# Will this change to a Trainium2 kernel pass its check?

The kernel runs 3 model parts in a row (fnetb, mingru, cerebras) on the 8 cores of one Trainium2 chip. It is written with Tile and Bass and kept as a source tree under src/, which a build step joins into one file. The check builds it, runs it in the instruction-level simulator with the race detector on, and compares the outputs with a reference. The source before the change passes.

## The change

~~~diff
--- a/src/cerebras/block.py
+++ b/src/cerebras/block.py
@@ -11,8 +11,8 @@
     env.put(hidden=hidden)
 def down(env):
     nc, take = env.nc, env.arena.take
-    hidden, w_down, x2 = env.get("hidden", "cerebras_w_down", "x2")
-    partial, parts, y = take("cerebras.partial"), take("cerebras.parts"), take("cerebras.y")
+    hidden, w_down = env.get("hidden", "cerebras_w_down")
+    partial, parts = take("cerebras.partial"), take("cerebras.parts")
     with env.exchange.open(parts[:]) as port:
         for c in range(3):
             cols = slice(c * 512, (c + 1) * 512)
@@ -20,8 +20,11 @@
             accumulate(env, ps[:], [(hidden[:, f, :], w_down[f][:, cols]) for f in range(HIDDEN_BLOCKS)])
             nc.vector.tensor_copy(partial[:, cols], ps[:]) if c % 2 else nc.scalar.activation(partial[:, cols], ps[:], ACT.Copy)
         port.all_to_all(partial[:])
+    env.put(parts=parts)
+def finish(env):
+    parts, x2, y = env.get("parts"), env.get("x2"), env.arena.take("cerebras.y")
     ps = env.arena.bank("sum", 0, [COLS])
     accumulate(env, ps[:], [(env.consts.ident[:], parts[:, r, :]) for r in range(CORES)])
-    nc.vector.tensor_tensor(y[:], ps[:], x2[:], ALU.add)
+    env.nc.vector.tensor_tensor(y[:], ps[:], x2[:], ALU.add)
     env.put(y2=y)
 
--- a/src/cerebras/norms.py
+++ b/src/cerebras/norms.py
@@ -1,7 +1,7 @@
 from concourse import bass
-from src.cerebras.config import BLOCKS, EPS
-from src.common.env import ALU, P
-from src.common.norms import center, mean_and_rstd
+from src.cerebras.config import BLOCKS, COLS, EPS
+from src.common.env import ALU, F32, P
+from src.common.norms import center, inverse_root, mean_and_rstd
 from src.common.turns import turn_out
 def clear_slots(env):
     h = env.arena.take("cerebras.h")
@@ -20,12 +20,14 @@
     own = h[:, 0, :, bass.ds(c.parity(nc.vector) * 64, 64)].rearrange("p m (g c) -> p m g c", g=4)
     nc.vector.tensor_copy(slots, own)
 def norm_m(env):
-    take = env.arena.take
-    x = env.get("all_x2")[:].rearrange("p r n -> p (r n)")
-    normed, h = take("cerebras.normed_m"), take("cerebras.h_m")
-    cols = [slice(i * 384, (i + 1) * 384) for i in range(4)]
-    moments, rstd = mean_and_rstd(env, [x[:, c] for c in cols], EPS, mark="x2")
-    center(env, [normed[:, c] for c in cols], [x[:, c] for c in cols], moments, rstd)
+    nc, take = env.nc, env.arena.take
+    all_x2, normed, h = env.get("all_x2"), take("cerebras.normed_m"), take("cerebras.h_m")
+    moments = env.arena.small("moments", [2])
+    env.marks.set("x2", nc.vector.bn_aggr(moments[:], all_x2[:, :, COLS:].bitcast(F32)))
+    rstd = inverse_root(env, moments[:, 1:2], EPS)
+    pairs = [slice(i, i + 2) for i in range(0, 8, 2)]
+    outs = [normed[:, p.start * COLS : p.stop * COLS].rearrange("p (r n) -> p r n", r=2) for p in pairs]
+    center(env, outs, [all_x2[:, p, :COLS] for p in pairs], moments, rstd)
     turn_out(env, normed[:], [h[:, m, :] for m in range(BLOCKS)], 0, "cerebras_g_m", "cerebras_b_m")
     env.put(cerebras_h_m=h)
 
--- a/src/cerebras/out_proj.py
+++ b/src/cerebras/out_proj.py
@@ -1,6 +1,6 @@
 from concourse import bass
 from src.cerebras.config import COLS, HEADS
-from src.common.env import ALU, P
+from src.common.env import ALU, F32, P
 from src.common.products import accumulate, add_rows
 def out_proj(env):
     nc, take = env.nc, env.arena.take
@@ -12,7 +12,8 @@
         accumulate(env, ps[:], [(heads[:, h * P : (h + 1) * P], w_o[:, h, :]) for h in range(HEADS)])
         add_rows(env, ps[:], env.consts.row("cerebras_b_o"))
         own = x[:, bass.ds((env.consts.number(nc.vector) % 4) * COLS, COLS)]
-        env.marks.set("mix", nc.vector.tensor_tensor(short[:], ps[:], own, ALU.add))
+        nc.vector.tensor_tensor(short[:, :COLS], ps[:], own, ALU.add)
+        nc.vector.bn_stats(short[:, COLS:].bitcast(F32), short[:, :COLS])
         port.all_gather(short[:])
         nc.vector.tensor_tensor(x2[:], ps[:], own, ALU.add)
         nc.gpsimd.tensor_tensor(x2[:], x2[:], env.get("bias_down")[:], ALU.add)
--- a/src/cerebras/plan.py
+++ b/src/cerebras/plan.py
@@ -1,5 +1,6 @@
 from src.cerebras.config import BLOCKS, COLS, CORE_HIDDEN, HALF_WIDTH, HIDDEN_BLOCKS, WIDTH
 from src.common.env import BF16, F32
+STATS = 12
 PLAN = {
     "keys_full": ("key", 0, [128, 128], BF16),
     "keys_shared": ("key", 32768, [64, 128], BF16),
@@ -30,13 +31,13 @@
     "mix_turned": ("act", 14848, [COLS], BF16),
     "all_mix": ("act", 15360, [8, COLS], BF16),
     "x2": ("act", 18432, [COLS], F32),
-    "x2_short": ("act", 19200, [COLS], BF16),
-    "all_x2": ("act", 19584, [8, COLS], BF16),
-    "normed_m": ("act", 22656, [WIDTH], BF16),
+    "x2_short": ("act", 19200, [COLS + STATS], BF16),
+    "all_x2": ("act", 19616, [8, COLS + STATS], BF16),
+    "normed_m": ("act", 22912, [WIDTH], BF16),
     "h_m": ("act", 6144, [BLOCKS, 128], BF16),
     "hidden": ("act", 9216, [HIDDEN_BLOCKS, 128], BF16),
     "parts": ("act", 10752, [8, COLS], BF16),
-    "partial": ("act", 25728, [WIDTH], BF16),
+    "partial": ("act", 26112, [WIDTH], BF16),
     "y": ("act", 3456, [COLS], BF16),
     "box": ("act", 19584, [8, COLS], BF16),
     "bias_down": ("const", 6720, [COLS], F32),
--- a/src/common/consts.py
+++ b/src/common/consts.py
@@ -10,16 +10,18 @@
     "ones": ("const", 768, [P], BF16),
     "place_row": ("const", 1024, [9], F32),
     "columns_0": ("const", 1088, [count(COLUMNS[: CUTS[1]])], F32),
-    "columns_1": ("const", 1184, [count(COLUMNS[CUTS[1] :])], F32),
+    "columns_1": ("const", 1184, [count(COLUMNS[CUTS[1] : CUTS[2]])], F32),
+    "columns_2": ("const", 1280, [count(COLUMNS[CUTS[2] :])], F32),
     "rows": ("const", 1536, [sum(n for _, n in ROWS)], BF16),
     "minus_half": ("const", 7520, [1], F32),
     "place_short": ("const", 7552, [9], BF16),
     "place": ("const", 7584, [9], F32),
     "column_rows_0": ("act", 6144, [P * count(COLUMNS[: CUTS[1]])], BF16),
-    "column_rows_1": ("wb", 16384, [P * count(COLUMNS[CUTS[1] :])], BF16),
+    "column_rows_1": ("act", 18432, [P * count(COLUMNS[CUTS[1] : CUTS[2]])], BF16),
+    "column_rows_2": ("wb", 16384, [P * count(COLUMNS[CUTS[2] :])], BF16),
     "heads": ("act", 29440, [P], BF16),
     "zeros": ("zero", 0, [192], BF16),
-    "early_rows": ("act", 12288, [sum(n for _, n in EARLY_ROWS)], BF16),
+    "early_rows": ("wb", 30208, [sum(n for _, n in EARLY_ROWS)], BF16),
 }
 def place_table():
     rows = []
--- a/src/common/exchange.py
+++ b/src/common/exchange.py
@@ -70,7 +70,8 @@
         dsts = [bass.Dst(self.dst, rid=p.peer_routing_id, pnc=p.peer_pid, write_sem=self.arrived.sem) for p in peers]
         return bass.RemoteDMATransfer(dma_engine_mask=engines, srcs=[src], dsts=dsts)
     def all_gather(self, src):
-        self.receive(self.cc.remote_dma_broadcast_einops(self.dst, src, remote_sem=self.arrived, repeat="R p f -> S p R f"))
+        dst, src = self.dst.bitcast(mybir.dt.int16), src.bitcast(mybir.dt.int16)
+        self.receive(self.cc.remote_dma_broadcast_einops(dst, src, remote_sem=self.arrived, repeat="R p f -> S p R f"))
     def all_to_all(self, src):
         total = self.cc.remote_dma_broadcast_einops(self.dst, src, remote_sem=self.arrived, rearrange="R p (S f) -> S p R f")
         self.receive(total)
--- a/src/common/norms.py
+++ b/src/common/norms.py
@@ -6,13 +6,11 @@
     nc.vector.tensor_scalar(rstd[:], square, eps, None, ALU.add)
     nc.gpsimd.tensor_tensor(rstd[:], rstd[:], env.consts.minus_half[:], ALU.pow)
     return rstd
-def mean_and_rstd(env, chunks, eps, mark=None):
+def mean_and_rstd(env, chunks, eps):
     nc, arena = env.nc, env.arena
     stats = arena.small("stats", [len(chunks), 6])
     for i, chunk in enumerate(chunks):
-        first = nc.vector.bn_stats(stats[:, i, :], chunk)
-        if mark and i == 0:
-            env.marks.set(mark, first)
+        nc.vector.bn_stats(stats[:, i, :], chunk)
     moments = arena.small("moments", [2])
     nc.vector.bn_aggr(moments[:], stats[:])
     return moments, inverse_root(env, moments[:, 1:2], eps)
@@ -25,11 +23,13 @@
             nc.scalar.activation(out, chunk, ACT.Identity, bias=shift[:], scale=rstd[:])
         else:
             nc.vector.tensor_scalar(out, chunk, moments[:, 0:1], rstd[:], ALU.subtract, ALU.mult)
-def rms_columns(env, row, normed, out, gain, bank, eps):
+def rms_columns(env, row, normed, out, gain, bank, eps, meanwhile=None):
     nc = env.nc
     width = row.shape[1]
     total = env.arena.small("squares", [1])
     nc.scalar.activation(normed, row, ACT.Square, scale=float(width) ** -0.5, accum_out=total[:])
+    if meanwhile:
+        meanwhile(env)
     rstd = inverse_root(env, total[:], eps)
     nc.vector.tensor_scalar(normed, row, rstd[:], None, ALU.mult)
     turn_out(env, normed, out, bank, gain)
--- a/src/common/vectors.py
+++ b/src/common/vectors.py
@@ -12,15 +12,15 @@
 )
 HEADS = ("cerebras_b_q", "cerebras_b_k")
 EARLY_ROWS = (("fnetb_g_b0", 768), ("fnetb_b_b0", 768))
-CUTS = (0, 3, len(COLUMNS))
+CUTS = (0, 3, 7, len(COLUMNS))
 def count(columns):
     return sum(n for _, n in columns)
 def load_vectors(env, engine):
     ins, take = env.ins, env.arena.take
     where, loads, tiles = {}, [], []
     wide = [(name, n * P) for name, n in COLUMNS]
-    for tile, names in (("const.column_rows_0", wide[: CUTS[1]]), ("const.early_rows", EARLY_ROWS), ("const.column_rows_1", wide[CUTS[1] :]),
-                        ("const.rows", ROWS)):
+    parts = [(f"const.column_rows_{i}", wide[CUTS[i] : CUTS[i + 1]]) for i in range(3)]
+    for tile, names in (*parts[:2], ("const.early_rows", EARLY_ROWS), parts[2], ("const.rows", ROWS)):
         tile = take(tile, parts=1)
         tiles.append(tile)
         at = 0
--- a/src/fnetb/norm_a.py
+++ b/src/fnetb/norm_a.py
@@ -10,6 +10,7 @@
         moments, rstd = mean_and_rstd(env, x, EPS)
         center(env, [normed[:, c * CHUNK : (c + 1) * CHUNK] for c in range(2)], x, moments, rstd)
         keep_columns(env)
+        keep_columns(env)
         outs = [x1[:, OWN, m * P : (m + 1) * P] for m in range(BLOCKS)]
         turn_out(env, normed[:], outs, 0, "fnetb_g_a0", "fnetb_b_a0")
         port.go(port.swap(x1[:, OWN, :]))
--- a/src/mingru/loads.py
+++ b/src/mingru/loads.py
@@ -5,8 +5,8 @@
     load_named(env, ("w_f", "w_f"), ("w_u", "w_u"))
 def load_side_and_out(env):
     load_named(env, ("w_y", "w_y"), ("w_o", "w_o"))
-def load_gate_up(env):
-    load_named(env, ("w_gate", "w_mgate"), ("w_up", "w_mup"))
-def load_down(env):
-    load_named(env, ("w_down", "w_mdown"))
+def load_gate(env):
+    load_named(env, ("w_gate", "w_mgate"))
+def load_up_and_down(env):
+    load_named(env, ("w_up", "w_mup"), ("w_down", "w_mdown"))
 
--- a/src/mingru/norms.py
+++ b/src/mingru/norms.py
@@ -3,19 +3,20 @@
 from src.common.norms import rms_columns
 from src.common.outputs import make_box
 from src.mingru.config import BLOCKS, EPS
-def norm(env, row, normed, h, gain, box=None):
+def norm(env, row, normed, h, gain, meanwhile, box=None):
     h = env.arena.take(h)
     with env.exchange.open(h[:, OTHER, :], box) as port:
         outs = [h[:, OWN, m * P : (m + 1) * P] for m in range(BLOCKS)]
-        rms_columns(env, row[:], env.arena.take(normed)[:], outs, gain, 0, EPS)
+        rms_columns(env, row[:], env.arena.take(normed)[:], outs, gain, 0, EPS, meanwhile)
         moves = [port.swap(h[:, OWN, :])]
         if box is not None:
             moves.append(port.to_box(env.get("y0")[:]))
         port.go(*moves)
         port.receive(16)
     return h
-def norm_a(env):
-    env.put(mingru_h=norm(env, env.get("y0"), "mingru.normed", "mingru.h", "mingru_g_a"))
-def norm_m(env):
-    env.put(mingru_h_m=norm(env, env.get("mingru_x1"), "mingru.normed_m", "mingru.h_m", "mingru_g_m", make_box(env, 0)))
+def norm_a(env, meanwhile):
+    env.put(mingru_h=norm(env, env.get("y0"), "mingru.normed", "mingru.h", "mingru_g_a", meanwhile))
+def norm_m(env, meanwhile):
+    row = env.get("mingru_x1")
+    env.put(mingru_h_m=norm(env, row, "mingru.normed_m", "mingru.h_m", "mingru_g_m", meanwhile, make_box(env, 0)))
 
--- a/src/mingru/recurrence.py
+++ b/src/mingru/recurrence.py
@@ -46,8 +46,7 @@
     side, local, prefix = env.get("side", "local", "prefix")
     for c in range(INNER_BLOCKS):
         nc.vector.tensor_tensor(prefix[:, c], prefix[:, c], side[:, c], ALU.mult)
-        engine = nc.gpsimd if c % 2 else nc.vector
-        engine.tensor_tensor(local[:, c], local[:, c], side[:, c], ALU.mult)
+        nc.gpsimd.tensor_tensor(local[:, c], local[:, c], side[:, c], ALU.mult)
 def finish_scans(env):
     local, prefix, start = env.get("local", "prefix", "start")
     trail = env.arena.take("mingru.trail")
--- a/src/schedule.py
+++ b/src/schedule.py
@@ -33,8 +33,8 @@
     return lambda env: env.stream.hold(mark)
 def table(function):
     return lambda env: load_table(env, function)
-def warm(products):
-    return lambda env: warm_up(env, products)
+def warm(products, bank=7):
+    return lambda env: warm_up(env, products, bank)
 STAGES = (
     ("f.load", fnetb_loads.load_transform),
     ("short", lambda env: env.stream.shorten()),
@@ -48,54 +48,57 @@
     ("c.load", keys_in(0, 2)),
     ("m.load", mingru_loads.load_side_and_out),
     ("c.load", keys_in(2, 4)),
-    ("m.load", mingru_loads.load_gate_up),
+    ("m.load", mingru_loads.load_gate),
     ("c.load", keys_in(4, 7)),
-    ("m.load", mingru_loads.load_down),
+    ("c.load", values_in(6, 9)),
+    ("m.load", mingru_loads.load_up_and_down),
     ("f.columns", lambda env: spread_columns(env, 7, 0)),
-    ("f.rows", fnetb_loads.spread_rows),
+    ("f.columns", lambda env: spread_columns(env, 6, 1)),
+    ("warm", warm(10, 1)),
     ("f.norm_a", norm_a),
     ("table", table(ACT.Gelu_apprx_tanh)),
     ("c.bias", cerebras_loads.pick_biases),
     ("m.place", lambda env: env.consts.spread_place(7)),
     ("f.up", fnetb_block.up),
     ("f.down", fnetb_block.down),
+    ("f.rows", fnetb_loads.spread_rows),
     ("table", table(ACT.Silu)),
-    ("c.keys", keys_turned(0, "aaa")),
-    ("f.columns", lambda env: spread_columns(env, 7, 1)),
+    ("c.keys", keys_turned(0, "aa")),
+    ("f.columns", lambda env: spread_columns(env, 7, 2)),
     ("f.norm_b", norm_b),
+    ("warm", warm(12, 1)),
     ("f.columns", keep_columns),
-    ("m.norm_a", mingru_norms.norm_a),
+    ("m.norm_a", lambda env: mingru_norms.norm_a(env, None)),
     ("m.scans", local_scans),
     ("m.share_ends", share_ends),
     ("m.side", side_branch),
     ("m.weigh", weigh_scans),
-    ("c.keys", keys_turned(3, "aaaaaa")),
+    ("c.keys", keys_turned(2, "aaaa")),
+    ("warm", warm(12, 1)),
     ("m.start", start_states),
+    ("c.load", keys_in(7, 8)),
     ("hold", hold("ends")),
-    ("c.load", keys_in(7, 8)),
     ("c.load", cerebras_loads.load_q),
     ("m.finish", finish_scans),
     ("m.out", out_proj),
     ("hold", hold("m.theirs")),
     ("c.load", cerebras_loads.load_kv),
     ("c.load", cerebras_loads.load_up),
-    ("c.keys", keys_turned(9, "aaaaa")),
-    ("m.norm_m", mingru_norms.norm_m),
+    ("m.norm_m", lambda env: mingru_norms.norm_m(env, keys_turned(6, "aaa"))),
     ("c.load", keys_in(11, 12)),
     ("c.load", keys_in(8, 11)),
-    ("c.load", values_in(0, 5)),
-    ("c.load", values_in(6, 7)),
+    ("c.load", values_in(0, 4)),
     ("m.gate_up", mingru_block.gate_up),
     ("c.clear", clear_spread),
     ("m.down", mingru_block.down),
     ("c.clear", cerebras_norms.clear_slots),
-    ("c.keys", keys_turned(14, "adadad")),
+    ("c.keys", keys_turned(9, "adadadada")),
     ("c.hand_over", hand_over),
-    ("c.keys", keys_turned(20, "adad")),
+    ("c.keys", keys_turned(18, "adadad")),
+    ("warm", warm(24)),
     ("c.norm_a", cerebras_norms.norm_a),
     ("hold", hold("x")),
-    ("c.load", values_in(7, 9)),
-    ("c.load", values_in(5, 6)),
+    ("c.load", values_in(4, 6)),
     ("c.load", values_in(9, 12)),
     ("c.load", cerebras_loads.load_out),
     ("c.query", query_and_key),
@@ -114,9 +117,9 @@
     ("c.mix", lambda env: weighted_sum(env, 1)),
     ("c.mix", mix),
     ("c.bias", cerebras_loads.spread_bias_down),
-    ("warm", warm(16)),
+    ("warm", warm(28)),
     ("c.out", cerebras_out),
-    ("warm", warm(24)),
+    ("warm", warm(50)),
     ("c.norm_m", cerebras_norms.norm_m),
     ("hold", hold("x2")),
     ("c.load", cerebras_loads.load_down),
@@ -124,6 +127,8 @@
     ("m.store", lambda env: store_tokens(env, 1, env.get("y1")[:])),
     ("c.up", cerebras_block.up),
     ("c.down", cerebras_block.down),
+    ("warm", warm(16)),
+    ("c.sum", cerebras_block.finish),
     ("c.store", lambda env: store_columns(env, 2, env.get("y2")[:], env.arena.take("cerebras.box"))),
 )
 def run(env):
~~~

## Review

The diff moves const.early_rows from act 12288 to wb 30208, splits column_rows into three tiles (act 6144, act 18432, wb 16384), and shifts f.rows after f.down in src/schedule.py. Starting from the hunk in src/common/consts.py: into which bytes do columns_1 and columns_2 go, and how large are they beside const.rows at 1536?

~~~text
$ cat -n src/common/consts.py | sed -n '1,75p'
1	import numpy as np
2	from concourse import bass
3	from concourse.masks import make_identity
4	from src.common.env import BF16, CORES, F32, P
5	from src.common.vectors import COLUMNS, CUTS, EARLY_ROWS, ROWS, count, load_vectors
6	BEFORE, NOT_BEFORE, ODD, EVEN = 0, 3, 6, 7
7	PLAN = {
8	    "ident": ("const", 0, [P], BF16),
9	    "ident32": ("const", 256, [P], F32),
10	    "ones": ("const", 768, [P], BF16),
11	    "place_row": ("const", 1024, [9], F32),
12	    "columns_0": ("const", 1088, [count(COLUMNS[: CUTS[1]])], F32),
13	    "columns_1": ("const", 1184, [count(COLUMNS[CUTS[1] :])], F32),
14	    "rows": ("const", 1536, [sum(n for _, n in ROWS)], BF16),
15	    "minus_half": ("const", 7520, [1], F32),
16	    "place_short": ("const", 7552, [9], BF16),
17	    "place": ("const", 7584, [9], F32),
18	    "column_rows_0": ("act", 6144, [P * count(COLUMNS[: CUTS[1]])], BF16),
19	    "column_rows_1": ("wb", 16384, [P * count(COLUMNS[CUTS[1] :])], BF16),
20	    "heads": ("act", 29440, [P], BF16),
21	    "zeros": ("zero", 0, [192], BF16),
22	    "early_rows": ("act", 12288, [sum(n for _, n in EARLY_ROWS)], BF16),
23	}
24	def place_table():
25	    rows = []
26	    for c in range(CORES):
27	        before = [float(q < c // 2) for q in range(3)]
28	        rows.append([*before, *(1.0 - b for b in before), float(c % 2), float(1 - c % 2), float(c % 2)])
29	    return np.array(rows, np.float32)
30	class Consts:
31	    def __init__(self, env):
32	        nc, arena = env.nc, env.arena
33	        self.env = env
34	        self.numbers = {engine: engine.partition_id() for engine in (nc.sync, nc.scalar, nc.vector)}
35	        self.ident32 = arena.take("const.ident32")
36	        make_identity(nc, self.ident32[:])
37	        self.ident = arena.take("const.ident")
38	        nc.vector.tensor_copy(self.ident[:], self.ident32[:])
39	        self.ones = arena.take("const.ones", parts=1)
40	        nc.vector.memset(self.ones[:], 1.0)
41	        self.minus_half = arena.take("const.minus_half")
42	        nc.vector.memset(self.minus_half[:], -0.5)
43	        self.load_place()
44	        self.vectors = load_vectors(env, nc.scalar)
45	        self.zeros = arena.take("const.zeros")
46	        nc.gpsimd.memset(self.zeros[:], 0.0)
47	    def column(self, name, block=0, n=1):
48	        columns, first, size = self.vectors.where[name]
49	        assert block + n <= size
50	        return columns[:, first + block : first + block + n]
51	    def row(self, name, first=0, n=None):
52	        rows, start, size = self.vectors.where[name]
53	        n = size - first if n is None else n
54	        return rows[:, start + first : start + first + n]
55	    def number(self, engine):
56	        return self.numbers[engine]
57	    def parity(self, engine):
58	        return self.number(engine) % 2
59	    def load_place(self):
60	        env = self.env
61	        table = env.nc.inline_tensor(place_table(), name="places")
62	        number = self.number(env.nc.scalar)
63	        self.x_own = env.arena.take("fnetb.x_own")
64	        self.place_row = env.arena.take("const.place_row", parts=1)
65	        sem = env.tc.alloc_semaphore("place")
66	        with env.tc.tile_critical(done={(sem, 32): [self.place_row[:], self.x_own[:]]}):
67	            env.nc.scalar.dma_start(out=self.x_own[:], in_=env.ins["fnetb_x"][bass.ds(number * P, P), :]).then_inc(sem, 16)
68	            env.nc.scalar.dma_start(out=self.place_row[:], in_=table[bass.ds(number, 1), :]).then_inc(sem, 16)
69	    def spread_place(self, bank):
70	        nc, arena = self.env.nc, self.env.arena
71	        short = arena.take("const.place_short", parts=1)
72	        nc.vector.tensor_copy(short[:], self.place_row[:])
73	        ps = arena.bank("place", bank, [9])
74	        nc.tensor.matmul(ps[:], self.ones[:], short[:], start=True, stop=True)
75	        self.place = arena.take("const.place")
~~~

The diff changes CUTS to (0, 3, 7, len(COLUMNS)) in src/common/vectors.py and loads the parts in a new order. From that hunk: what are the names and counts in COLUMNS, so that each columns tile and column_rows tile gets a size, and how does spread_columns use the parts, the bank and the index?

~~~text
$ cat -n src/common/vectors.py | sed -n '1,75p'
1	from types import SimpleNamespace
2	from src.common.env import ACT, BF16, P
3	from src.common.products import every
4	COLUMNS = (
5	    ("fnetb_g_a0", 6), ("fnetb_b_a0", 6), ("fnetb_b_m0up", 12),
6	    ("mingru_g_a", 6), ("mingru_b_u", 6), ("mingru_b_f", 6), ("mingru_g_m", 6),
7	    ("cerebras_g_a", 12), ("cerebras_b_a", 12),
8	    ("cerebras_g_m", 12), ("cerebras_b_m", 12), ("cerebras_b_up", 6),
9	)
10	ROWS = (
11	    ("fnetb_b_m0down", 768), ("mingru_b_o", 768), ("cerebras_b_o", 192), ("cerebras_b_v", 384), ("cerebras_b_down", 192),
12	)
13	HEADS = ("cerebras_b_q", "cerebras_b_k")
14	EARLY_ROWS = (("fnetb_g_b0", 768), ("fnetb_b_b0", 768))
15	CUTS = (0, 3, len(COLUMNS))
16	def count(columns):
17	    return sum(n for _, n in columns)
18	def load_vectors(env, engine):
19	    ins, take = env.ins, env.arena.take
20	    where, loads, tiles = {}, [], []
21	    wide = [(name, n * P) for name, n in COLUMNS]
22	    for tile, names in (("const.column_rows_0", wide[: CUTS[1]]), ("const.early_rows", EARLY_ROWS), ("const.column_rows_1", wide[CUTS[1] :]),
23	                        ("const.rows", ROWS)):
24	        tile = take(tile, parts=1)
25	        tiles.append(tile)
26	        at = 0
27	        for name, n in names:
28	            loads.append((tile[:, at : at + n], ins[name].rearrange("(o n) -> o n", o=1)))
29	            where[name] = (tile, at, n)
30	            at += n
31	    heads = take("const.heads", parts=6)
32	    loads += [(heads[3 * i : 3 * i + 3, :], ins[name].rearrange("(h e) -> h e", e=P)) for i, name in enumerate(HEADS)]
33	    sem = env.tc.alloc_semaphore("vectors")
34	    with env.tc.tile_critical(done={(sem, 16 * len(loads)): [tile[:] for tile in (*tiles, heads)]}):
35	        for out, in_ in loads:
36	            engine.dma_start(out=out, in_=in_).then_inc(sem, 16)
37	    return SimpleNamespace(where=where, heads=heads, waiting=[])
38	def spread_columns(env, bank, part):
39	    v = env.consts.vectors
40	    first, last = CUTS[part : part + 2]
41	    sums = env.arena.bank("columns", bank, [count(COLUMNS[first:last])])
42	    tile = env.arena.take(f"const.columns_{part}")
43	    v.waiting.append((tile, sums))
44	    at = 0
45	    for name, n in COLUMNS[first:last]:
46	        row, begin, size = v.where[name]
47	        for k in range(n):
48	            env.nc.tensor.matmul(sums[:, at + k : at + k + 1], row[:, begin:][:, every(n, k, 0, size)], env.consts.ones[:, :1],
49	                                 start=True, stop=True)
50	        v.where[name] = (tile, at, n)
51	        at += n
52	def keep_columns(env):
53	    tile, sums = env.consts.vectors.waiting.pop(0)
54	    env.nc.vector.tensor_copy(tile[:], sums[:])
55	def turn_heads(env, bank):
56	    turned = env.arena.bank("heads", bank, [2, 3], dtype=BF16)
57	    env.nc.tensor.transpose(turned[:].rearrange("p v h -> p (v h)"), env.consts.vectors.heads[:], env.consts.ident[:6, :6])
58	    return turned
59	def spread_row(env, name, out, bank):
60	    nc = env.nc
61	    n = out.shape[1]
62	    step = 384 if n % 384 == 0 else n
63	    for first in range(0, n, step):
64	        ps = env.arena.bank("spread_row", bank, [step])
65	        nc.tensor.matmul(ps[:], env.consts.ones[:], env.consts.row(name, first, step), start=True, stop=True)
66	        nc.scalar.activation(out[:, first : first + step], ps[:], ACT.Copy)
~~~

Counts show columns_1 ends at 1184 + 24*4 = 1280, columns_2 at 1280 + 54*4 = 1496, below rows; column_rows_1 fills act 18432 to 18432 + 24*128*2 = 24576, column_rows_2 wb 16384 to 30208, early_rows wb 30208 to 33280. Memory overlap, waits and queue blocking stay open. From the fnetb hunk and the PLAN naming: which fnetb tiles lie in act 18432-24576 or wb 30208-33280?

~~~text
$ cat -n src/fnetb/plan.py | sed -n '1,50p'
1	from src.common.env import BF16, F32
2	from src.fnetb.config import BLOCKS, HALF_HIDDEN, HIDDEN_BLOCKS, TIME_BLOCKS, TOKENS, WIDTH
3	PLAN = {
4	    "x": ("key", 0, [2, WIDTH], BF16, 4),
5	    "width": ("key", 12288, [2, 2, WIDTH], BF16, 3),
6	    "time": ("key", 30720, [2, TOKENS], BF16),
7	    "turned_time": ("key", 34816, [TIME_BLOCKS, 256], BF16),
8	    "x_own": ("key", 38912, [WIDTH], BF16),
9	    "mixed": ("key", 40448, [BLOCKS, 256], BF16),
10	    "w_up": ("val", 0, [2, HALF_HIDDEN], BF16, BLOCKS // 2),
11	    "w_down": ("val", 18432, [4, WIDTH], BF16, HIDDEN_BLOCKS // 4),
12	    "normed": ("act", 0, [WIDTH], BF16),
13	    "x1": ("act", 3072, [2, WIDTH], BF16),
14	    "hidden": ("act", 6144, [HIDDEN_BLOCKS, 2, 128], BF16),
15	    "mine": ("act", 12288, [WIDTH], BF16),
16	    "theirs": ("act", 15360, [WIDTH], BF16),
17	    "sum": ("act", 18432, [WIDTH], F32),
18	    "gain": ("act", 24576, [WIDTH], BF16),
19	    "bias": ("act", 26112, [WIDTH], BF16),
20	    "y": ("act", 27648, [WIDTH], BF16),
21	}
~~~

The vectors code shows one tile_critical on the scalar engine filling the row tiles, and keep_columns popping a list in order. Following the tiles moved to wb by the consts hunk: which plan entries across src/ are placed in wb, at what offsets and shapes, and which file defines the arena that orders tiles sharing bytes?

~~~text
$ grep -rnE '"wb"|"wa"|class Arena|def (take|bank|small|load_named|warm_up)\b' src
src/common/arena.py:8:    "wa": (106496, 36864),
src/common/arena.py:9:    "wb": (143360, 36864),
src/common/arena.py:16:class Arena:
src/common/arena.py:29:    def take(self, name, copy=0, parts=P):
src/common/arena.py:37:    def bank(self, name, bank, shape=(512,), dtype=F32, parts=P):
src/common/arena.py:41:    def small(self, tag, shape, dtype=F32, parts=P):
src/common/tables.py:4:def warm_up(env, products, bank=7):
src/common/consts.py:19:    "column_rows_1": ("wb", 16384, [P * count(COLUMNS[CUTS[1] :])], BF16),
src/mingru/plan.py:5:    "w_f": ("wa", 0, [3, HALF_INNER], BF16, BLOCKS // 3),
src/mingru/plan.py:6:    "w_u": ("wa", 9216, [3, HALF_INNER], BF16, BLOCKS // 3),
src/mingru/plan.py:7:    "w_y": ("wa", 18432, [3, HALF_INNER], BF16, BLOCKS // 3),
src/mingru/plan.py:8:    "w_o": ("wa", 27648, [3, WIDTH], BF16, INNER_BLOCKS // 3),
src/mingru/plan.py:9:    "w_gate": ("wb", 0, [3, HALF_HIDDEN], BF16, BLOCKS // 3),
src/mingru/plan.py:10:    "w_up": ("wb", 12288, [3, HALF_HIDDEN], BF16, BLOCKS // 3),
src/mingru/plan.py:11:    "w_down": ("wb", 24576, [4, WIDTH], BF16, HIDDEN_BLOCKS // 4),
src/mingru/loads.py:1:def load_named(env, *names):
src/cerebras/plan.py:10:    "w_q": ("wa", 0, [BLOCKS, 256], BF16),
src/cerebras/plan.py:11:    "w_k": ("wa", 6144, [BLOCKS, 256], BF16),
src/cerebras/plan.py:12:    "w_v": ("wa", 12288, [BLOCKS, 256], BF16),
src/cerebras/plan.py:13:    "w_up": ("wa", 18432, [4, CORE_HIDDEN], BF16, BLOCKS // 4),
src/cerebras/plan.py:14:    "w_down": ("wa", 0, [2, WIDTH], BF16, HIDDEN_BLOCKS // 2),
src/cerebras/plan.py:15:    "spread_q": ("wb", 0, [6144], BF16),
src/cerebras/plan.py:16:    "spread_p0": ("wb", 12288, [4096], BF16),
src/cerebras/plan.py:17:    "spread_p1": ("wb", 20480, [2048], BF16),
src/cerebras/plan.py:18:    "w_o": ("wb", 24576, [BLOCKS, COLS], BF16),
~~~

Plans show fnetb.sum at act 18432 inside column_rows_1, fnetb.gain at act 24576 just past it, and mingru w_up at wb 12288 and w_down at wb 24576 over column_rows_2 and early_rows, while their m.load stages precede the readers. From load_named and env.stream in the schedule hunk: where is the stream defined, and who uses it?

~~~text
$ grep -rnE 'stream|marks\.|class .*(Stream|Marks)' src
src/main.py:8:from src.common.stream import Stream
src/main.py:21:        env.stream = Stream(env)
src/schedule.py:33:    return lambda env: env.stream.hold(mark)
src/schedule.py:40:    ("short", lambda env: env.stream.shorten()),
src/common/halves.py:21:        env.marks.set(mark, nc.gpsimd.tensor_copy(spot[:], theirs[:, 0:1]))
src/common/stream.py:4:class Stream:
src/common/stream.py:7:        self.ring = [env.tc.alloc_semaphore(f"stream_{i}") for i in range(FIRST_DEPTH)]
src/common/stream.py:23:            wait_for(self.env, section, self.holder, "the stream is held")
src/common/env.py:13:        self.arena = self.consts = self.exchange = self.stream = None
src/common/exchange.py:22:                                    sems=len(written), stream=f"turn_{self.turn % 2}") as cc:
src/common/norms.py:15:            env.marks.set(mark, first)
src/common/ordering.py:5:class Marks:
src/fnetb/block.py:14:            env.marks.set("x1", done)
src/fnetb/loads.py:4:    take, ins, stream = env.arena.take, env.ins, env.stream
src/fnetb/loads.py:6:    stream.load(time, [(time[:, i, :], ins[name][:, :]) for i, name in enumerate(("fnetb_cos_t", "fnetb_sin_t"))])
src/fnetb/loads.py:9:        stream.load(tile, [(tile[:], rows[:, 2 * i : 2 * i + 2, :])])
src/fnetb/loads.py:12:        stream.load(tile, [(tile[:, j], rows[j][:, 2 * i : 2 * i + 2, :]) for j in range(2)])
src/fnetb/loads.py:15:    env.put(fnetb_w_up=env.stream.rows("fnetb.w_up", "fnetb_w_m0up"))
src/fnetb/loads.py:17:    env.put(fnetb_w_down=env.stream.rows("fnetb.w_down", "fnetb_w_m0down"))
src/fnetb/norm_b.py:9:    env.marks.set("f.sums", add_halves(env, own, theirs, total))
src/mingru/chain.py:31:    env.marks.set("ends", nc.vector.tensor_tensor(a[:], product, before, ALU.mult))
src/mingru/block.py:18:            env.marks.set("h_m", gated)
src/mingru/block.py:29:    env.marks.set("y1", add_halves(env, own, x1, y))
src/mingru/recurrence.py:32:                env.marks.set("h", gated)
src/mingru/out_proj.py:13:    env.marks.set("m.sums", add_halves(env, own, theirs, x1))
src/mingru/loads.py:3:        env.put(**{f"mingru_{name}": env.stream.rows(f"mingru.{name}", f"mingru_{source}")})
src/cerebras/cache.py:23:        env.stream.load(tile, [(tile[s * 32 : (s + 1) * 32].rearrange("p g j e -> p g (j e)"), rows[s]) for s in range(4)])
src/cerebras/cache.py:36:        env.stream.load(tile, pieces)
src/cerebras/out_proj.py:15:        env.marks.set("mix", nc.vector.tensor_tensor(short[:], ps[:], own, ALU.add))
src/cerebras/loads.py:8:    env.stream.load(tile, [(tile[:, :, :P], rows[:, :, full]), (tile[:, :, P:], rows[:, :, P : 2 * P])])
src/cerebras/loads.py:17:    env.stream.load(tile, [(tile[:], env.ins["cerebras_w_o"].rearrange("(h p) n -> p h n", p=P))])
src/cerebras/loads.py:20:    env.put(cerebras_w_up=env.stream.rows("cerebras.w_up", "cerebras_w_up"))
src/cerebras/loads.py:22:    env.put(cerebras_w_down=env.stream.rows("cerebras.w_down", "cerebras_w_down"))
src/cerebras/norms.py:17:    env.marks.set("x", centered)
~~~

The grep pointed to src/common/arena.py lines 8 to 41 for the wa and wb regions, take, bank and small, and the plan output left open how overlap is ordered. From there: does take give Tile one tile per name, and does bank do likewise?

~~~text
$ cat -n src/common/arena.py | sed -n '1,60p'
1	from math import prod
2	from concourse import bass
3	from src.common.env import BF16, F32, P
4	ZONES = {
5	    "const": (0, 8192),
6	    "key": (8192, 49152),
7	    "val": (57344, 49152),
8	    "wa": (106496, 36864),
9	    "wb": (143360, 36864),
10	    "act": (180224, 30720),
11	    "zero": (210944, 384),
12	}
13	BANK_BYTES = 2048
14	BANKS = 8
15	SIZE = {BF16: 2, F32: 4}
16	class Arena:
17	    def __init__(self, tc, stack, plans):
18	        self.sbuf = stack.enter_context(tc.tile_pool(name="arena", bufs=1))
19	        self.psum = stack.enter_context(tc.tile_pool(name="banks", bufs=1, space=bass.MemoryType.PSUM))
20	        self.small_pool = stack.enter_context(tc.tile_pool(name="small", bufs=2))
21	        self.plan = {f"{layer}.{name}": spec for layer, plan in plans.items() for name, spec in plan.items()}
22	        for name, (zone, at, shape, dtype, *copies) in self.plan.items():
23	            need = prod(shape) * SIZE[dtype] * (copies[0] if copies else 1)
24	            assert at % 32 == 0 and at + need <= ZONES[zone][1], f"{name} does not fit in zone {zone}: {at} + {need}"
25	        self.serial = 0
26	    def label(self, name):
27	        self.serial += 1
28	        return f"{name.replace('.', '_')}_{self.serial}"
29	    def take(self, name, copy=0, parts=P):
30	        zone, at, shape, dtype, *copies = self.plan[name]
31	        assert copy < (copies[0] if copies else 1)
32	        offset = ZONES[zone][0] + at + copy * prod(shape) * SIZE[dtype]
33	        label = self.label(name)
34	        return self.sbuf.tile([parts, *shape], dtype, name=label, tag=label, offset=offset)
35	    def take_all(self, name):
36	        return [self.take(name, i) for i in range(self.plan[name][4])]
37	    def bank(self, name, bank, shape=(512,), dtype=F32, parts=P):
38	        assert prod(shape) * SIZE[dtype] <= (BANKS - bank) * BANK_BYTES
39	        label = self.label(f"ps_{name}")
40	        return self.psum.tile([parts, *shape], dtype, name=label, tag=label, offset=bank * BANK_BYTES)
41	    def small(self, tag, shape, dtype=F32, parts=P):
42	        return self.small_pool.tile([parts, *shape], dtype, name=tag, tag=tag)
~~~

Arena shows each take makes a fresh tag at a fixed offset, so overlap must be ordered by Tile's tracking of bytes; what stream does with it stays open. The schedule hunk moves values_in(6,9) ahead of f.columns and f.norm_a, and keys_in(7,8) ahead of a hold. Which tiles are placed in zones key and val, and where do the holds sit?

~~~text
$ grep -rnE '"(val|key)", |hold\(|"normed_k|def (keys_in|values_in|keys_turned|spread_rows|add_halves|every)' src
src/schedule.py:26:def keys_in(first, last):
src/schedule.py:28:def keys_turned(first, engines):
src/schedule.py:30:def values_in(first, last):
src/schedule.py:32:def hold(mark):
src/schedule.py:33:    return lambda env: env.stream.hold(mark)
src/schedule.py:74:    ("hold", hold("ends")),
src/schedule.py:79:    ("hold", hold("m.theirs")),
src/schedule.py:96:    ("hold", hold("x")),
src/schedule.py:121:    ("hold", hold("x2")),
src/common/products.py:1:def every(n, i, first=0, last=None):
src/common/halves.py:30:def add_halves(env, own, theirs, out):
src/common/stream.py:13:    def hold(self, mark):
src/fnetb/plan.py:4:    "x": ("key", 0, [2, WIDTH], BF16, 4),
src/fnetb/plan.py:5:    "width": ("key", 12288, [2, 2, WIDTH], BF16, 3),
src/fnetb/plan.py:6:    "time": ("key", 30720, [2, TOKENS], BF16),
src/fnetb/plan.py:7:    "turned_time": ("key", 34816, [TIME_BLOCKS, 256], BF16),
src/fnetb/plan.py:8:    "x_own": ("key", 38912, [WIDTH], BF16),
src/fnetb/plan.py:9:    "mixed": ("key", 40448, [BLOCKS, 256], BF16),
src/fnetb/plan.py:10:    "w_up": ("val", 0, [2, HALF_HIDDEN], BF16, BLOCKS // 2),
src/fnetb/plan.py:11:    "w_down": ("val", 18432, [4, WIDTH], BF16, HIDDEN_BLOCKS // 4),
src/fnetb/loads.py:18:def spread_rows(env):
src/mingru/plan.py:12:    "keep": ("val", 0, SCAN, F32),
src/mingru/plan.py:13:    "feed": ("val", 6144, SCAN, F32),
src/mingru/plan.py:14:    "prefix": ("val", 12288, SCAN, F32),
src/mingru/plan.py:15:    "side": ("val", 18432, SCAN, BF16),
src/mingru/plan.py:16:    "trail": ("val", 21504, SCAN, BF16),
src/cerebras/plan.py:4:    "keys_full": ("key", 0, [128, 128], BF16),
src/cerebras/plan.py:5:    "keys_shared": ("key", 32768, [64, 128], BF16),
src/cerebras/plan.py:6:    "raw_key": ("key", 32768, [16, 128], BF16, 4),
src/cerebras/plan.py:7:    "raw_val": ("val", 36864, [16, 128], BF16, 3),
src/cerebras/plan.py:8:    "raw_low": ("val", 20480, [16, 128], BF16, 1),
src/cerebras/plan.py:9:    "values": ("val", 0, [4, 4, 128], BF16, 12),
~~~

The grep for stream pointed to src/common/stream.py, where line 23 waits for a holder, and arena alone does not say how a tile over live bytes is delayed. From there: on which engine do the stream loads run, and what ring of semaphores and depth do they use?

~~~text
$ cat -n src/common/stream.py | sed -n '1,60p'
1	from src.common.env import P
2	from src.common.ordering import wait_for
3	FIRST_DEPTH, DEPTH = 8, 4
4	class Stream:
5	    def __init__(self, env):
6	        self.env = env
7	        self.ring = [env.tc.alloc_semaphore(f"stream_{i}") for i in range(FIRST_DEPTH)]
8	        self.turn = 0
9	        self.depth = FIRST_DEPTH
10	        self.holder = None
11	    def shorten(self):
12	        self.depth = DEPTH
13	    def hold(self, mark):
14	        self.holder = self.env.marks[mark]
15	    def load(self, tile, pieces):
16	        tc, sem = self.env.tc, self.ring[self.turn % self.depth]
17	        self.turn += 1
18	        with tc.tile_critical(done={(sem, 16 * len(pieces)): [tile[:]]}):
19	            section = tc.active_crit_inst
20	            for out, in_ in pieces:
21	                self.env.nc.sync.dma_start(out=out, in_=in_).then_inc(sem, 16)
22	        if self.holder is not None:
23	            wait_for(self.env, section, self.holder, "the stream is held")
24	            self.holder = None
25	    def rows(self, name, source, first=0, last=None):
26	        weight = name if isinstance(name, Weight) else Weight(self.env, name)
27	        rows = self.env.ins[source].rearrange("(p k) n -> p k n", p=P)
28	        for i in range(first, len(weight.tiles) if last is None else last):
29	            at = i * weight.per
30	            self.load(weight.tiles[i], [(weight.tiles[i][:], rows[:, at : at + weight.per, :])])
31	        return weight
32	class Weight:
33	    def __init__(self, env, name):
34	        self.tiles = env.arena.take_all(name)
35	        self.per = self.tiles[0].shape[1]
36	    def __getitem__(self, k):
37	        return self.tiles[k // self.per][:, k % self.per, :]
~~~

Stream loads all run on nc.sync with a ring of 4 after shorten; rows takes its tiles at emission, and mingru uses val 0 to 24576, so values 6 to 8 at 24576 to 36864 meet fnetb.w_down. The earlier grep pointed to src/cerebras/cache.py lines 23 and 36 for the moved loads. Do keys_in, keys_turned and values_in use raw tiles or mingru bytes that the new order (keys 7 early, values 6-8, values 0-3, turned indices) could block?

~~~text
$ cat -n src/cerebras/cache.py | sed -n '1,75p'
1	from concourse import bass
2	from src.common.env import ACT, P
3	from src.common.turns import turn_blocks
4	QUADS = 4
5	FULL = 8
6	KEY_CHUNKS = (8, 4)
7	RAW = [("raw_key", 0), ("raw_key", 1), ("raw_key", 2), ("raw_key", 3), ("raw_val", 0), ("raw_val", 1), ("raw_val", 2),
8	       ("raw_key", 0), ("raw_val", 0), ("raw_val", 1), ("raw_val", 2), ("raw_low", 0)]
9	def one_head(env, source, shared):
10	    parity = env.consts.parity(env.nc.sync)
11	    if shared:
12	        return source[bass.ds(parity * 64, 64), 1:2, :, :].rearrange("n o t e -> (n o) t e")
13	    return source[:, bass.ds(parity * 2, 1), :, :].rearrange("n o t e -> (n o) t e")
14	def load_values(env, chunks):
15	    n = 4 * QUADS
16	    for chunk in chunks:
17	        tile = env.arena.take("cerebras.values", chunk)
18	        env.live.setdefault("values", {})[chunk] = tile
19	        shared = chunk >= FULL
20	        first = n * (chunk - FULL * shared)
21	        head = one_head(env, env.ins["cerebras_v_past"], shared)[first : first + n]
22	        rows = head.rearrange("(g s) (i j) e -> s i g (j e)", s=4, j=4)
23	        env.stream.load(tile, [(tile[s * 32 : (s + 1) * 32].rearrange("p g j e -> p g (j e)"), rows[s]) for s in range(4)])
24	def load_keys(env, chunks):
25	    for chunk in chunks:
26	        name, slot = RAW[chunk]
27	        tile = env.arena.take(f"cerebras.{name}", slot)
28	        env.live.setdefault("raw_keys", {})[chunk] = tile
29	        shared = chunk >= KEY_CHUNKS[0]
30	        head = one_head(env, env.ins["cerebras_k_past"], shared)
31	        if shared:
32	            first = 16 * (chunk - KEY_CHUNKS[0])
33	            pieces = [(tile[h * 64 : (h + 1) * 64], head[:, h * 64 + first : h * 64 + first + 16, :]) for h in range(2)]
34	        else:
35	            pieces = [(tile[:], head[:, 16 * chunk : 16 * (chunk + 1), :])]
36	        env.stream.load(tile, pieces)
37	def turn_keys(env, groups, engines):
38	    keys, raw = env.live.setdefault("keys", {}), env.get("raw_keys")
39	    for group, engine in zip(groups, engines, strict=True):
40	        chunk, half = divmod(group, 2)
41	        head = int(chunk >= KEY_CHUNKS[0])
42	        if head not in keys:
43	            keys[head] = env.arena.take(("cerebras.keys_full", "cerebras.keys_shared")[head])
44	        turned = turn_blocks(env, 6 + group % 2, [raw[chunk][:, 8 * half + t, :] for t in range(8)], "keys")
45	        first = 8 * (group - 2 * KEY_CHUNKS[0] * head)
46	        if head:
47	            out = keys[1][:].rearrange("p n (h t) -> p h n t", h=2)[:, :, :, first : first + 8]
48	            source = turned[:].rearrange("p t (h n) -> p h n t", h=2)
49	        else:
50	            out, source = keys[0][:, :, first : first + 8], turned[:].rearrange("p t n -> p n t")
51	        env.nc.vector.tensor_copy(out, source) if engine == "d" else env.nc.scalar.activation(out, source, ACT.Copy)
~~~

RAW answers: keys 8, 9, 10 reuse the raw_val slots of keys 4, 5, 6, whose groups 9 to 13 now come after keys_in(8,11), not before; key 7 reuses slot 0, turned earlier. These loads on nc.sync can thus wait for groups behind m.gate_up and m.down. Which lines put other work on sync, read marks, or place the banks met by warm(n, 1) and spread_columns(6, 1)?

~~~text
$ grep -rnE 'sync|marks\[|arena\.bank\(|turn_blocks\(' src
src/common/halves.py:11:            ps = env.arena.bank("other", 2 + c)
src/common/halves.py:24:        ps = env.arena.bank("own", 4 + c)[:, :CHUNK]
src/common/outputs.py:13:            nc.sync.dma_start(out=rows[:, 0, :], in_=y)
src/common/outputs.py:14:            nc.sync.dma_start(out=rows[:, 1:, :], in_=box[:, 1:, :])
src/common/outputs.py:22:            nc.sync.dma_start(out=columns[:, 0, :], in_=y)
src/common/outputs.py:23:            nc.sync.dma_start(out=columns[:, 1:, :], in_=box[:, 1:, :])
src/common/stream.py:14:        self.holder = self.env.marks[mark]
src/common/stream.py:21:                self.env.nc.sync.dma_start(out=out, in_=in_).then_inc(sem, 16)
src/common/tables.py:5:    ps = env.arena.bank("warm", bank, [192])
src/common/consts.py:34:        self.numbers = {engine: engine.partition_id() for engine in (nc.sync, nc.scalar, nc.vector)}
src/common/consts.py:73:        ps = arena.bank("place", bank, [9])
src/common/vectors.py:41:    sums = env.arena.bank("columns", bank, [count(COLUMNS[first:last])])
src/common/vectors.py:56:    turned = env.arena.bank("heads", bank, [2, 3], dtype=BF16)
src/common/vectors.py:64:        ps = env.arena.bank("spread_row", bank, [step])
src/common/turns.py:3:def turn_blocks(env, bank, blocks, name="turn"):
src/common/turns.py:5:    turned = env.arena.bank(name, bank, [len(blocks), rows], BF16)
src/common/turns.py:12:    turned = [env.arena.bank("turn", bank + i, [(blocks + 1) // 2, P], BF16) for i in range(2)]
src/common/exchange.py:31:                self.cc.wait_entry_barrier(synchronizes=[self.box if self.dst is None else self.dst])
src/fnetb/block.py:10:        ps = env.arena.bank("up", i % 4, [slots.stop - slots.start, P])
src/fnetb/transform.py:9:        ps = turn_blocks(env, i, [time[:, i, every(TIME_BLOCKS, k)] for k in range(TIME_BLOCKS)])
src/fnetb/transform.py:15:    sums = [env.arena.bank("mix", 2 + j, [2, 256]) for j in range(3)]
src/fnetb/transform.py:27:    outs = [env.arena.bank("width", 5 + c) for c in range(2)]
src/mingru/block.py:12:            ps.append(env.arena.bank("gate_up", bank, [slots.stop - slots.start, P]))
src/mingru/recurrence.py:8:    ps = env.arena.bank("project", bank, [slots.stop - slots.start, P])
src/cerebras/mix.py:9:    ps = env.arena.bank("mix", head, [P])
src/cerebras/mix.py:27:            t = turn_blocks(env, 6 + head, [out[:, head, :]])
src/cerebras/block.py:8:        ps = env.arena.bank("up", 2 + f % 2, [P])
src/cerebras/block.py:19:            ps = env.arena.bank("down", 4 + c)
src/cerebras/block.py:23:    ps = env.arena.bank("sum", 0, [COLS])
src/cerebras/cache.py:10:    parity = env.consts.parity(env.nc.sync)
src/cerebras/cache.py:44:        turned = turn_blocks(env, 6 + group % 2, [raw[chunk][:, 8 * half + t, :] for t in range(8)], "keys")
src/cerebras/scores.py:15:    ps = env.arena.bank("scores", 2 + head, [P])
src/cerebras/scores.py:27:        ps = env.arena.bank("new", 6 + head, [P])
src/cerebras/out_proj.py:11:        ps = env.arena.bank("out", 0, [COLS])
src/cerebras/loads.py:7:    full = bass.ds(env.consts.parity(env.nc.sync) * (2 * P), P)
src/cerebras/softmax.py:23:    turned = env.arena.bank("weights", 4 + head, [4, P], BF16)
src/cerebras/qkv.py:6:    ps = env.arena.bank("project", bank, [P])
src/cerebras/qkv.py:22:        ps = env.arena.bank("v", head, [P])
src/build.py:15:FUNCS = (ast.FunctionDef, ast.AsyncFunctionDef, ast.Lambda)
src/build.py:28:        if isinstance(n, (ast.FunctionDef, ast.AsyncFunctionDef, ast.ClassDef)):
(41 lines in all)
~~~

Those lines show nc.sync in the stream, stream.py:21, and the store DMAs in outputs.py, and no other dma_start on sync. They also show width outs in PSUM banks 5 and 6, which spread_columns(6,1) meets. Following the cerebras plan hunk: which act tiles at 10000 and up now share bytes with all_x2 (19616 to 22880), normed_m (22912 to 25984) and partial (26112 to 29184), above all tiles that the later m.store reads?

~~~text
$ grep -rnE '"act", [12][0-9]{4}|"y1?", |store_tokens\(' src
src/schedule.py:123:    ("f.store", lambda env: store_tokens(env, 0, env.get("y0")[:])),
src/schedule.py:124:    ("m.store", lambda env: store_tokens(env, 1, env.get("y1")[:])),
src/common/outputs.py:8:def store_tokens(env, index, y):
src/common/consts.py:20:    "heads": ("act", 29440, [P], BF16),
src/common/consts.py:22:    "early_rows": ("act", 12288, [sum(n for _, n in EARLY_ROWS)], BF16),
src/fnetb/plan.py:15:    "mine": ("act", 12288, [WIDTH], BF16),
src/fnetb/plan.py:16:    "theirs": ("act", 15360, [WIDTH], BF16),
src/fnetb/plan.py:17:    "sum": ("act", 18432, [WIDTH], F32),
src/fnetb/plan.py:18:    "gain": ("act", 24576, [WIDTH], BF16),
src/fnetb/plan.py:19:    "bias": ("act", 26112, [WIDTH], BF16),
src/fnetb/plan.py:20:    "y": ("act", 27648, [WIDTH], BF16),
src/mingru/plan.py:24:    "mine": ("act", 12288, [WIDTH], BF16),
src/mingru/plan.py:25:    "theirs": ("act", 15360, [WIDTH], BF16),
src/mingru/plan.py:26:    "sum": ("act", 18432, [WIDTH], F32),
src/mingru/plan.py:28:    "h_m": ("act", 24576, [2, WIDTH], BF16),
src/mingru/plan.py:30:    "mine_m": ("act", 13824, [WIDTH], BF16),
src/mingru/plan.py:31:    "theirs_m": ("act", 16896, [WIDTH], BF16),
src/mingru/plan.py:32:    "y": ("act", 29184, [WIDTH], BF16),
src/mingru/block.py:29:    env.marks.set("y1", add_halves(env, own, x1, y))
src/cerebras/plan.py:22:    "normed": ("act", 21504, [WIDTH], BF16),
src/cerebras/plan.py:28:    "weights": ("act", 12288, [4, 4, 32], BF16, 2),
src/cerebras/plan.py:29:    "mix": ("act", 14336, [2, 128], BF16),
src/cerebras/plan.py:30:    "mix_turned": ("act", 14848, [COLS], BF16),
src/cerebras/plan.py:31:    "all_mix": ("act", 15360, [8, COLS], BF16),
src/cerebras/plan.py:32:    "x2": ("act", 18432, [COLS], F32),
src/cerebras/plan.py:33:    "x2_short": ("act", 19200, [COLS], BF16),
src/cerebras/plan.py:34:    "all_x2": ("act", 19584, [8, COLS], BF16),
src/cerebras/plan.py:35:    "normed_m": ("act", 22656, [WIDTH], BF16),
src/cerebras/plan.py:38:    "parts": ("act", 10752, [8, COLS], BF16),
src/cerebras/plan.py:39:    "partial": ("act", 25728, [WIDTH], BF16),
src/cerebras/plan.py:41:    "box": ("act", 19584, [8, COLS], BF16),
~~~

The fnetb plan and transform.py:27 leave two orders undecided: bank 6 holds a width sum when spread_columns(6,1) is emitted, and f.rows now follows f.down with gain at act 24576. Following both into src/fnetb: who reads the width outs in norm_a relative to keep_columns, and which bank and tiles does spread_rows use beside f.down and norm_b?

~~~text
$ grep -rnE '^def |outs|accumulate|matmul|spread_row|keep_columns|center\(|mean_and|env\.(get|put)|open\(|take\(|halves' src/fnetb
src/fnetb/norm_a.py:2:from src.common.halves import OTHER, OWN
src/fnetb/norm_a.py:3:from src.common.norms import center, mean_and_rstd
src/fnetb/norm_a.py:5:from src.common.vectors import keep_columns
src/fnetb/norm_a.py:7:def norm_a(env):
src/fnetb/norm_a.py:8:    x, x1, normed = env.get("mixed_x"), env.arena.take("fnetb.x1"), env.arena.take("fnetb.normed")
src/fnetb/norm_a.py:9:    with env.exchange.open(x1[:, OTHER, :]) as port:
src/fnetb/norm_a.py:10:        moments, rstd = mean_and_rstd(env, x, EPS)
src/fnetb/norm_a.py:11:        center(env, [normed[:, c * CHUNK : (c + 1) * CHUNK] for c in range(2)], x, moments, rstd)
src/fnetb/norm_a.py:12:        keep_columns(env)
src/fnetb/norm_a.py:13:        outs = [x1[:, OWN, m * P : (m + 1) * P] for m in range(BLOCKS)]
src/fnetb/norm_a.py:14:        turn_out(env, normed[:], outs, 0, "fnetb_g_a0", "fnetb_b_a0")
src/fnetb/norm_a.py:17:    env.put(x1=x1)
src/fnetb/block.py:2:from src.common.halves import OWN, half_sums
src/fnetb/block.py:3:from src.common.products import accumulate, add_rows, add_to, every, own_first
src/fnetb/block.py:5:def up(env):
src/fnetb/block.py:7:    x1, w_up = env.get("x1", "fnetb_w_up")
src/fnetb/block.py:8:    hidden = env.arena.take("fnetb.hidden")
src/fnetb/block.py:11:        accumulate(env, ps[:], [(w_up[k][:, every(HIDDEN_BLOCKS, f)], x1[:, slots, k * P : (k + 1) * P]) for k in range(BLOCKS)])
src/fnetb/block.py:15:    env.put(hidden=hidden)
src/fnetb/block.py:16:def down(env):
src/fnetb/block.py:17:    x1, hidden, w_down = env.get("x1", "hidden", "fnetb_w_down")
src/fnetb/block.py:19:        accumulate(env, out, [(hidden[:, f, slot, :], w_down[f][:, cols]) for f in range(HIDDEN_BLOCKS)])
src/fnetb/block.py:25:    env.put(fnetb_sums=half_sums(env, "fnetb.mine", "fnetb.theirs", part, rest))
src/fnetb/loads.py:2:from src.common.vectors import spread_row
src/fnetb/loads.py:3:def load_transform(env):
src/fnetb/loads.py:5:    time, x, width = take("fnetb.time"), env.arena.take_all("fnetb.x"), env.arena.take_all("fnetb.width")
src/fnetb/loads.py:13:    env.put(time=time, x=x, width=width, x_own=env.consts.x_own)
src/fnetb/loads.py:14:def load_up(env):
src/fnetb/loads.py:15:    env.put(fnetb_w_up=env.stream.rows("fnetb.w_up", "fnetb_w_m0up"))
src/fnetb/loads.py:16:def load_down(env):
src/fnetb/loads.py:17:    env.put(fnetb_w_down=env.stream.rows("fnetb.w_down", "fnetb_w_m0down"))
src/fnetb/loads.py:18:def spread_rows(env):
src/fnetb/loads.py:19:    gain, bias = env.arena.take("fnetb.gain"), env.arena.take("fnetb.bias")
src/fnetb/loads.py:20:    spread_row(env, "fnetb_g_b0", gain, 0)
src/fnetb/loads.py:21:    spread_row(env, "fnetb_b_b0", bias, 1)
src/fnetb/loads.py:22:    env.put(fnetb_gain=gain, fnetb_bias=bias)
src/fnetb/norm_b.py:2:from src.common.halves import add_halves
src/fnetb/norm_b.py:3:from src.common.norms import mean_and_rstd
src/fnetb/norm_b.py:5:def norm_b(env):
src/fnetb/norm_b.py:7:    (own, theirs), gain, bias = env.get("fnetb_sums", "fnetb_gain", "fnetb_bias")
(59 lines in all)
~~~

The lines show spread_rows in banks 0 and 1 while half sums use 2+c and 4+c, norm_a centering x before keep_columns, and partial ending at 26112+3072 = 29184, where mingru.y begins. Bodies of exchange.py, Tile's release rule and the row-to-bank path of transform.py stay unread. The question left is whether the changed kernel builds, runs free of races and matches the reference.

## Verdict

1. The change moves early_rows to wb 30208, splits columns, puts f.rows after f.down, reorders loads, and gathers statistics with x2. 2. At act 12288, fnetb.mine would have waited on rows read after f.down; early_rows has left those bytes. column_rows_1 (18432-24576) meets fnetb.sum, and reaches neither theirs (15360) nor gain (24576). columns_1 and columns_2 end at 1280 and 1496, below 1536. 3. mingru w_up and w_down, taken earlier, cover column_rows_2 and early_rows. The old order likewise took w_up before column_rows_1 was read; Tile likely delays the load. Its rule was not read, so this is open but weighed low. 4. Bank 6: spread_columns(6,1) likely waits for the width sum; norm_a lines 10 and 11 read x before keep_columns at line 12, so no cycle shows. spread_rows uses banks 0 and 1, half sums 2+c and 4+c. 5. The heaviest risk: keys 8-10 reuse slots of keys 4-6, whose groups 9-13 now follow m.down. The sync grep shows stream loads and stores; the stores at schedule lines 123-124 come later, so the wait likely ends. values 6-8 meet fnetb.w_down and stay above mingru's val tiles, which end at 24576. 6. x2_short ends at 19608, all_x2 at 22880, normed_m at 25984, partial at 29184; mingru.y starts at 29184. The mix mark has no hold. 7. The int16 gather was not opened and stays open; likely bit-preserving. Expected: passes.

Forecast: passes.

## The check

~~~text
tile_stack_fnetb_mingru_cerebras.py: 43 modules, 1456 lines
Relative error of output 0 in the simulator: 3.581e-03
Relative error of output 1 in the simulator: 6.006e-03
Relative error of output 2 in the simulator: 7.166e-03
1 passed
~~~

## What the pass rests on

The changed kernel passed, with errors between 3.581e-03 and 7.166e-03, so the open hazards did not fire. The build does not show what safety rests on. The early_rows hunk vacated act 12288, where fnetb.mine lies. Following half_sums from src/fnetb/block.py line 25: which engines write mine, and would such a write stand ahead of the spread_row copies on the scalar engine?

~~~text
$ cat -n src/common/halves.py | sed -n '1,40p'
1	from src.common.env import ACT, ALU, P
2	CHUNK = 384
3	WIDTH = 2 * CHUNK
4	OWN, OTHER = 0, 1
5	def half_sums(env, mine, theirs, part, rest=None, mark=None):
6	    nc = env.nc
7	    mine, theirs = env.arena.take(mine), env.arena.take(theirs)
8	    cols = [slice(c * CHUNK, (c + 1) * CHUNK) for c in range(2)]
9	    with env.exchange.open(theirs[:]) as port:
10	        for c in range(2):
11	            ps = env.arena.bank("other", 2 + c)
12	            part(ps[:, :CHUNK], OTHER, cols[c])
13	            if c:
14	                nc.scalar.activation(mine[:, cols[c]], ps[:, :CHUNK], ACT.Copy)
15	            else:
16	                nc.vector.tensor_copy(mine[:, cols[c]], ps[:, :CHUNK])
17	        port.go(port.swap(mine[:]))
18	        port.receive(16)
19	    if mark:
20	        spot = env.arena.small("spot", [1])
21	        env.marks.set(mark, nc.gpsimd.tensor_copy(spot[:], theirs[:, 0:1]))
22	    own = []
23	    for c in range(2):
24	        ps = env.arena.bank("own", 4 + c)[:, :CHUNK]
25	        part(ps, OWN, cols[c])
26	        if rest:
27	            rest(ps, cols[c])
28	        own.append(ps)
29	    return own, theirs
30	def add_halves(env, own, theirs, out):
31	    added = []
32	    for c, ps in enumerate(own):
33	        cols = slice(c * CHUNK, (c + 1) * CHUNK)
34	        added.append(env.nc.vector.tensor_tensor(out[:, cols], ps, theirs[:, cols], ALU.add))
35	    return added[0]
~~~

From the consts hunk: what is the placement line of early_rows as it now stands in src/, and do other lines in src/ name early_rows?

~~~text
$ grep -rnE early_rows src
src/common/consts.py:24:    "early_rows": ("wb", 30208, [sum(n for _, n in EARLY_ROWS)], BF16),
src/common/vectors.py:23:    for tile, names in (*parts[:2], ("const.early_rows", EARLY_ROWS), parts[2], ("const.rows", ROWS)):
~~~

The read showed that half_sums writes mine on vector for c = 0 and on scalar for c = 1 (lines 16 and 14), and the grep gave line 24 of src/common/consts.py as the placement. fnetb.mine lies at act 12288 to 13824, which early_rows would fill again to 15360. Does the kernel still build when early_rows alone goes back to act 12288, with f.rows left after f.down?

Moving early_rows off act 12288 lets f.down write fnetb.mine before f.rows reads the rows. If they share bytes, the scalar copy into mine at halves.py line 14 waits for the spread_row matmuls. Each row of 768 takes two matmuls in one bank, bank 0 for the gain, and the second needs the scalar copy of the first out of the bank. That copy stands behind the blocked copy into mine on scalar, a cycle. Tile should find it at the build.

~~~diff
--- a/src/common/consts.py
+++ b/src/common/consts.py
@@ -21,7 +21,7 @@
     "column_rows_2": ("wb", 16384, [P * count(COLUMNS[CUTS[2] :])], BF16),
     "heads": ("act", 29440, [P], BF16),
     "zeros": ("zero", 0, [192], BF16),
-    "early_rows": ("wb", 30208, [sum(n for _, n in EARLY_ROWS)], BF16),
+    "early_rows": ("act", 12288, [sum(n for _, n in EARLY_ROWS)], BF16),
 }
 def place_table():
     rows = []
~~~

Likely a deadlock at the build: Tile's scheduler should report that the slot of fnetb.mine waits for the release of const.early_rows, with a spread matmul of f.rows unable to start. The 8 cores should never run.

~~~text
tile_stack_fnetb_mingru_cerebras.py: 43 modules, 1456 lines
E   concourse.bass_interp.DeadlockException: Deadlock detected!
E   Tile fnetb_mine_102_971 (needed by I-990, InstTensorCopy from src/common/halves.py:16) is waiting for a slot of tag 'fnetb_mine_102' (without tag= or offset=, a tile's tag is its name) of pool 'arena' (bufs=1); live tiles on the bytes of that tag's free slots: const_early_rows_9_131.
E   Tile mingru_w_up_58_506 (needed by I-5155, InstRemoteWaitInc from src/common/stream.py:18) is waiting for a slot of tag 'mingru_w_up_58' (without tag= or offset=, a tile's tag is its name) of pool 'arena' (bufs=1); live tiles on the bytes of that tag's free slots: const_column_rows_2_10_132.
E   Tile ps_spread_row_111_1181 (needed by I-1182, InstMatmult from src/common/vectors.py:65) is waiting for a slot of tag 'ps_spread_row_111' (without tag= or offset=, a tile's tag is its name) of pool 'banks' (bufs=1); live tiles on the bytes of that tag's free slots: ps_spread_row_110_1178.
E   If tiles on the same bytes must be live at the same time, give one of them other bytes, for example with offset= or a larger ring window.
Core 0 deadlocked waiting for tile slot fnetb_mine_102_971 (space=SB, bytes=196608, tag=Some("fnetb_mine_102_arena_95")) in I-990
Core 0 deadlocked waiting for tile slot fnetb_mine_102_971 (space=SB, bytes=196608, tag=Some("fnetb_mine_102_arena_95")) in I-1004
Core 0 deadlocked waiting for tile slot mingru_w_up_58_506 (space=SB, bytes=786432, tag=Some("mingru_w_up_58_arena_95")) in I-5155
Core 0 deadlocked waiting for tile slot ps_spread_row_111_1181 (space=PSUM, bytes=262144, tag=Some("ps_spread_row_111_banks_98")) in I-1182
(cores stuck: [0]; every core's waits and its program are in check.log)
1 failed
~~~

## Why

The change places const.early_rows at wb 30208, off the bytes of fnetb.mine at act 12288, so half_sums in src/common/halves.py can write mine although f.rows now follows f.down. The run that moved only early_rows back to act 12288 bears this out: Tile's scheduler deadlocked at the build, with fnetb_mine waiting on live const_early_rows and ps_spread_row_111 on live ps_spread_row_110. The scalar copy at halves.py line 14, emitted before the scalar copy at vectors.py line 66, likely closes the cycle; the printed messages cite neither line. The runs do not isolate the other moves, such as the key loads or the int16 gather. Here the build held with early_rows on mine's bytes and f.rows before f.down, or off them and f.rows after; it deadlocked with early_rows on them and f.rows after.

Read before the verdict: src/common/consts.py:1-75, src/common/vectors.py:1-75, src/fnetb/plan.py:1-50, src/common/arena.py:1-60, src/common/stream.py:1-60, src/cerebras/cache.py:1-75.
